# Will this change to a Trainium2 kernel pass its check?

The kernel runs 3 model parts in a row (lintf, moonenc, read2) on the 8 cores of one Trainium2 chip. It is written with Tile and Bass and kept as a source tree under src/, which a build step joins into one file. The check builds it, runs it in the instruction-level simulator with the race detector on, and compares the outputs with a reference. The source before the change passes.

## The change

~~~diff
--- a/src/lintf/finish.py
+++ b/src/lintf/finish.py
@@ -23,14 +23,13 @@
 class Second:
     def __init__(self, k, t, x):
         self.k, self.t, self.x = k, t, x
-    def tensor(self):
-        total(self.k, self.t, 1).then_inc(self.k.e2, 1)
-    def others(self):
+    def copy(self):
         self.k.nc.scalar.copy(self.x[:], self.t.y0[0][:, :416]).then_inc(self.k.e1, 1)
-        self.k.nc.vector.wait_ge(self.k.e2, 1)
-        add(self.k, self.t, 1).then_inc(self.k.e3, 1)
-        self.k.nc.vector.drain()
-    def finish(self, done):
-        done[(self.k.e1, 1)] = [self.x, self.t.y0[0]]
-        done[(self.k.e2, 1)], done[(self.k.e3, 1)] = uses(self.k, self.t, 1)
+    def end(self, done):
+        k = self.k
+        total(k, self.t, 1).then_inc(k.e2, 1)
+        k.nc.vector.wait_ge(k.e2, 1)
+        add(k, self.t, 1).then_inc(k.e3, 1)
+        done[(k.e1, 1)] = [self.x, self.t.y0[0]]
+        done[(k.e2, 1)], done[(k.e3, 1)] = uses(k, self.t, 1)
 
--- a/src/moonenc/enter.py
+++ b/src/moonenc/enter.py
@@ -52,7 +52,7 @@
 def run(k, t, l, rows, beside=None):
     done, c, b = {}, k.const, k.banks
     with k.tc.tile_critical(name=f"moon_enter{l}", done=done):
-        norm.run(k, t, rows[:, :WIDTH], "moonenc_g_a", l, 0, 0, 0, 1 if beside else 17, beside)
+        norm.run(k, t, rows[:, :WIDTH], "moonenc_g_a", l, 0, 0, 0, 8 if beside else 17, beside)
         norm.ready(k, 0, 0)
         project(k, t, l, 0)
         project(k, t, l, 1)
@@ -79,6 +79,6 @@
         done[(k.val, 2)] = [t.hT, weight(t, "w_v", l), b[4], b[5]]
         done[(k.val_a, 2)] = [t.out, b[4], b[5]]
         if beside:
-            beside.finish(done)
+            beside.end(done)
         whole(done)
 
--- a/src/moonenc/norm.py
+++ b/src/moonenc/norm.py
@@ -8,8 +8,6 @@
     norms.stats(k, 0, x, OWN, EPS)
     norms.shift(k, 0, OWN)
     norms.scale(k, 0, t.h[:], x, OWN, nc.vector)
-    if beside:
-        beside.tensor()
     warm.inline(k, PSUM["idle"], idle)
     nc.tensor.wait_ge(k.scaled, 1)
     for g in range(2):
@@ -24,7 +22,7 @@
         put.then_inc((k.flip_a, k.flip_d)[g], 1)
     warm.inline(k, PSUM["idle"], 2)
     if beside:
-        beside.others()
+        beside.copy()
 def ready(k, left_a, left_d):
     k.nc.tensor.wait_ge(k.flip_a, left_a + 1)
     k.nc.tensor.wait_ge(k.flip_d, left_d + 1)
~~~

## Review

The change splits class Second in src/lintf/finish.py into copy and end, and moves the matrix work after the norm in src/moonenc/enter.py. This call opens src/lintf/finish.py: what do total, add and uses touch, and which semaphores do they name?

~~~text
$ cat -n src/lintf/finish.py | sed -n '1,60p'
1	from src.common.arena import PSUM
2	from src.common.core import Alu, whole
3	from src.common.products import product, row_of_ones
4	from src.lintf.config import OWN
5	BANKS = PSUM["lintf.finish"]
6	def total(k, t, c):
7	    cols = slice(512 * c, 512 * c + 512)
8	    parts = [(k.const.ident[:OWN, :OWN], t.part[:, r, cols]) for r in range(8)]
9	    return product(k, k.banks[BANKS[c]][:OWN, :], [row_of_ones(k, OWN, k.const.b_mdown[:, cols]), *parts])
10	def add(k, t, c):
11	    return k.nc.vector.tensor_tensor(t.y0[c][:], k.banks[BANKS[c]][:OWN, :], t.res[:, 512 * c:512 * c + 512], op=Alu.add)
12	def uses(k, t, c):
13	    return [t.part, k.const.ones, k.const.b_mdown, k.const.ident, k.banks[BANKS[c]]], [t.y0[c], t.res, k.banks[BANKS[c]]]
14	def first(k, t):
15	    done = {}
16	    with k.tc.tile_critical(name="lintf_finish", done=done):
17	        total(k, t, 0).then_inc(k.mm, 1)
18	        k.nc.tensor.nop().then_inc(k.pace, 1)
19	        k.nc.vector.wait_ge(k.mm, 1)
20	        add(k, t, 0).then_inc(k.mm_d, 1)
21	        done[(k.mm, 1)], done[(k.mm_d, 1)] = uses(k, t, 0)
22	        whole(done)
23	class Second:
24	    def __init__(self, k, t, x):
25	        self.k, self.t, self.x = k, t, x
26	    def tensor(self):
27	        total(self.k, self.t, 1).then_inc(self.k.e2, 1)
28	    def others(self):
29	        self.k.nc.scalar.copy(self.x[:], self.t.y0[0][:, :416]).then_inc(self.k.e1, 1)
30	        self.k.nc.vector.wait_ge(self.k.e2, 1)
31	        add(self.k, self.t, 1).then_inc(self.k.e3, 1)
32	        self.k.nc.vector.drain()
33	    def finish(self, done):
34	        done[(self.k.e1, 1)] = [self.x, self.t.y0[0]]
35	        done[(self.k.e2, 1)], done[(self.k.e3, 1)] = uses(self.k, self.t, 1)
~~~

The same question extends to the caller: in src/moonenc/enter.py, what runs inside the critical section between norm.run and the new beside.end, and which engine order and completion entries does it set?

~~~text
$ cat -n src/moonenc/enter.py | sed -n '1,80p'
1	from src.common.arena import PSUM
2	from src.common import flips, norms
3	from src.common.core import Alu, whole
4	from src.common.products import product
5	from src.moonenc import norm
6	from src.moonenc.config import HEAD, HEADS, KP, KT, OWN, TURN, WIDTH
7	from src.moonenc.plan import weight
8	BANKS, V_BANKS, FLIP_BANKS = PSUM["moon.k_q"], PSUM["moon.v"], PSUM["moon.heads"]
9	def project(k, t, l, n):
10	    w = weight(t, ("w_k", "w_q")[n], l)
11	    steps = [(t.hT[:KP, kk, :], w[:, kk, :]) for kk in range(KT)]
12	    product(k, k.banks[BANKS[n]][:OWN, :WIDTH], steps).then_inc(k.mm, 1)
13	def values(k, t, l, g):
14	    w = weight(t, "w_v", l)
15	    for j in range(4):
16	        at = HEAD * (4 * g + j)
17	        steps = [(w[:, kk, at:at + HEAD], t.hT[:KP, kk, :]) for kk in range(KT)]
18	        put = product(k, k.banks[V_BANKS[g]][:HEAD, OWN * j:OWN * j + OWN], steps)
19	    put.then_inc(k.val, 1)
20	def keep_values(k, t, g):
21	    k.nc.scalar.wait_ge(k.val, g + 1)
22	    src = k.banks[V_BANKS[g]][:HEAD, :4 * OWN].rearrange("p (h t) -> p h t", h=4)
23	    k.nc.scalar.copy(t.out[:, 4 * g:4 * g + 4, 2, :], src).then_inc(k.val_a, 1)
24	def turn(k, t, n):
25	    nc, z = k.nc, k.banks[BANKS[n]][:OWN, :WIDTH].rearrange("p (h e) -> p h e", h=HEADS)[:, :, :TURN]
26	    hd, shape = (t.hd_k, t.hd_q)[n], [OWN, HEADS, TURN]
27	    by = [t.turn[:, 2 * n + j].rearrange("p h d e -> p h (d e)") for j in range(2)]
28	    nc.vector.wait_ge(k.mm, 1 + n)
29	    for j in range(2):
30	        table = t.tab[:, j:j + 1].rearrange("p o d e -> p o (d e)").to_broadcast(shape)
31	        put = nc.vector.tensor_tensor(by[j], z, table, op=Alu.mult)
32	    put.then_inc(k.low, 1)
33	    nc.vector.drain()
34	    cos, sin = t.turn[:, 2 * n], t.turn[:, 2 * n + 1]
35	    out = hd[:, :, :TURN].rearrange("p h (d e) -> p h d e", e=2)
36	    nc.vector.tensor_tensor(out[:, :, :, 0], cos[:, :, :, 0], sin[:, :, :, 1], op=Alu.subtract)
37	    nc.vector.tensor_tensor(out[:, :, :, 1], cos[:, :, :, 1], sin[:, :, :, 0], op=Alu.add).then_inc(k.top, 1)
38	def rest(k, t, n):
39	    z = k.banks[BANKS[n]][:OWN, :WIDTH].rearrange("p (h e) -> p h e", h=HEADS)
40	    k.nc.scalar.wait_ge(k.low, n + 1)
41	    k.nc.scalar.copy((t.hd_k, t.hd_q)[n][:, :, TURN:], z[:, :, TURN:]).then_inc(k.exp, 1)
42	def flip(k, t, n):
43	    hd = (t.hd_k, t.hd_q)[n]
44	    k.nc.tensor.wait_ge(k.top, n + 1)
45	    k.nc.tensor.wait_ge(k.exp, n + 1)
46	    flips.flip(k, FLIP_BANKS[n], [hd[:, h, :] for h in range(HEADS)], OWN).then_inc(k.flip, 1)
47	def keep(k, t, n):
48	    engine, event = ((k.nc.scalar, k.flip_a), (k.nc.vector, k.flip_d))[n]
49	    engine.wait_ge(k.flip, 3 + n)
50	    src = k.half(FLIP_BANKS[n])[:HEAD, :HEADS * OWN].rearrange("p (h t) -> p h t", h=HEADS)
51	    flips.copy_out(engine, t.out[:, :, n, :], src).then_inc(event, 1)
52	def run(k, t, l, rows, beside=None):
53	    done, c, b = {}, k.const, k.banks
54	    with k.tc.tile_critical(name=f"moon_enter{l}", done=done):
55	        norm.run(k, t, rows[:, :WIDTH], "moonenc_g_a", l, 0, 0, 0, 1 if beside else 17, beside)
56	        norm.ready(k, 0, 0)
57	        project(k, t, l, 0)
58	        project(k, t, l, 1)
59	        values(k, t, l, 0)
60	        turn(k, t, 0)
61	        rest(k, t, 0)
62	        flip(k, t, 0)
63	        values(k, t, l, 1)
64	        turn(k, t, 1)
65	        keep_values(k, t, 0)
66	        keep(k, t, 0)
67	        rest(k, t, 1)
68	        flip(k, t, 1)
69	        keep_values(k, t, 1)
70	        keep(k, t, 1)
71	        norms.finish(k, done, 1, rows)
72	        done[(k.flip, 4)] = [t.h, t.hd_k, t.hd_q, c.ident, b[3], b[5], b[6], b[7]]
73	        done[(k.flip_a, 2)] = [t.hT, c.late_f, t.out, b[3], b[7]]
74	        done[(k.flip_d, 2)] = [t.hT, c.late_f, t.out, b[5], b[6]]
75	        done[(k.mm, 2)] = [t.hT, weight(t, "w_k", l), weight(t, "w_q", l), b[0], b[2]]
76	        done[(k.low, 2)] = [t.tab, b[0], b[2]]
77	        done[(k.top, 2)] = [t.turn, t.hd_k, t.hd_q]
78	        done[(k.exp, 2)] = [t.hd_k, t.hd_q, b[0], b[2]]
79	        done[(k.val, 2)] = [t.hT, weight(t, "w_v", l), b[4], b[5]]
80	        done[(k.val_a, 2)] = [t.out, b[4], b[5]]
~~~

Those lines showed total on tensor with e2, add on vector with e3, and the copy on scalar with e1; the old total preceded the flips and the new one stands at the end of the moon_enter section. Hazards: bank BANKS[1] shared with the moon banks, a lost drain, the counts of e1 to e3, and later slots of part, res and y0. The printed lines of src/lintf/finish.py and src/moonenc/enter.py do not show who else uses e1, e2 and e3 or who builds Second. Which lines of src name these semaphores, Second, or the beside argument?

~~~text
$ grep -rnE '\be[123]\b|Second\(|beside|finish\.(first|Second)' src
src/common/core.py:13:    "e0", "e1", "e2", "e3",
src/common/exchange.py:34:    beside = view(room, other[0])
src/common/exchange.py:35:    arrived(cc, first + 1, gather(cc, first + 1, beside, other[0], "R p n -> S R p n"), room)
src/common/exchange.py:38:    store_rows(k, beside, other[1])
src/moonenc/norm.py:5:def run(k, t, x, gain, l, flipped, left_a, left_d, idle, beside=None):
src/moonenc/norm.py:11:    if beside:
src/moonenc/norm.py:12:        beside.tensor()
src/moonenc/norm.py:26:    if beside:
src/moonenc/norm.py:27:        beside.others()
src/moonenc/layer.py:8:def enter_and_share(k, t, l, rows, beside=None):
src/moonenc/layer.py:10:        enter.run(k, t, l, rows, beside)
src/moonenc/weigh.py:7:    k.nc.tensor.wait_ge(k.e1, 2)
src/moonenc/weigh.py:18:    k.nc.tensor.wait_ge(k.e1, 1)
src/moonenc/enter.py:52:def run(k, t, l, rows, beside=None):
src/moonenc/enter.py:55:        norm.run(k, t, rows[:, :WIDTH], "moonenc_g_a", l, 0, 0, 0, 1 if beside else 17, beside)
src/moonenc/enter.py:81:        if beside:
src/moonenc/enter.py:82:            beside.finish(done)
src/moonenc/scores.py:9:        k.nc.gpsimd.tensor_copy(dst[:HEAD].rearrange("p (r t) -> p r t", r=8), t.got[:HEAD, :, n, :]).then_inc(k.e1, 1)
src/moonenc/attend.py:53:    done[(k.e1, 2)] = [t.got, t.kB, t.vB]
src/read2/readout.py:11:    nc.vector.tensor_copy(t.xK[:].rearrange("p k (r a) -> p k r a", r=8), t.hA[:].rearrange("p r k a -> p k r a")).then_inc(k.e3, 1)
src/read2/readout.py:14:        nc.vector.tensor_scalar(t.hf[:, kk, :], t.xK[:, kk, :], gain[:, kk:kk + 1], None, op0=Alu.mult).then_inc(k.e3, 1)
src/read2/readout.py:18:    put.then_inc(k.e3, 1)
src/read2/readout.py:26:            k.nc.tensor.wait_ge(k.e3, 2 + kk)
src/read2/readout.py:29:        k.nc.tensor.wait_ge(k.e3, 6)
src/read2/readout.py:144:    done[(k.e3, 6)] = [t.hA, t.xK, t.hf, k.const.cols]
src/read2/merge.py:18:    softmax.weights(k, t.wt[:], t.sA[:, :, 0], 1.0, t.tiny[:, 0:1]).then_inc(k.e1, 1)
src/read2/merge.py:19:    nc.vector.wait_ge(k.e1, 1)
src/read2/merge.py:26:    nc.vector.tensor_scalar(t.all[:], t.wt[:], t.tiny[:, 2:3], None, op0=Alu.mult).then_inc(k.e3, 1)
src/read2/merge.py:28:    nc.scalar.wait_ge(k.e3, 1)
src/read2/merge.py:30:        flips.gain_out(nc.vector, t.diag[:, r, :], k.const.ident[:], t.all[:, r:r + 1]).then_inc(k.e2, 1)
src/read2/merge.py:37:            nc.tensor.wait_ge((k.e2, k.mm_a)[r % 2], r // 2 + 1)
src/read2/merge.py:46:        done[(k.e1, 1)] = [t.oA, t.tiny]
src/read2/merge.py:47:        done[(k.e2, 4)] = [t.oA, t.wt, t.all, t.tiny, t.diag, k.const.ident]
src/read2/merge.py:48:        done[(k.e3, 1)] = [t.all]
src/read2/enter.py:11:        nc.scalar.copy(t.x2[:, WIDTH:], x[:OWN, 96:160]).then_inc(k.e1, 1)
src/read2/enter.py:13:        nc.tensor.wait_ge(k.e1, 1)
src/read2/enter.py:18:        done[(k.e1, 1)] = [t.x2, x]
src/lintf/layer.py:34:    return last.Second(k, t, x)
src/lintf/fold.py:8:    engine, event = (k.nc.scalar, k.e2) if n < 4 else (k.nc.vector, k.e3)
src/lintf/fold.py:15:    product(k, k.banks[V][:1, :128], steps).then_inc(k.e1, 1)
(60 lines in all)
~~~

src/lintf/layer.py line 34 builds Second. Which x does it pass, and what runs before moon_enter?

~~~text
$ cat -n src/lintf/layer.py | sed -n '1,40p'
1	from src.common import exchange
2	from src.common.core import BF, whole
3	from src.lintf import attend, fold, mlp, outproj
4	from src.lintf import finish as last
5	def attend_and_share(k, t):
6	    with exchange.open_(k, 1, t.mixA) as cc:
7	        attend.run(k, t)
8	        gain = exchange.scatter(cc, 0, t.mixA[:], t.mixT[:].rearrange("p s i a -> p s (i a)"), "R p S t -> S p R t")
9	        exchange.arrived(cc, 0, gain, t.mixA)
10	def fold_up(k, t):
11	    done = {}
12	    with k.tc.tile_critical(name="lintf_fold", done=done):
13	        fold.up(k, t)
14	        fold.up_uses(k, t, done)
15	        whole(done)
16	def project_and_share(k, t):
17	    with exchange.open_(k, 5, *t.h2A) as cc:
18	        outproj.run(k, t)
19	        gains = {c: exchange.gather(cc, c, t.h2A[c][:], t.h2T[c][:], "R p k t -> S p R k t", sent=4) for c in mlp.ORDER}
20	        for c in mlp.ORDER:
21	            exchange.arrived(cc, c, gains[c], t.h2A[c])
22	        exchange.left(k, cc, 4, 4, *t.h2T)
23	def expand_and_share(k, t):
24	    with exchange.open_(k, 2, t.part) as cc:
25	        mlp.run(k, t)
26	        gain = 0
27	        for i in range(6):
28	            gain += exchange.scatter(cc, 0, t.part[16 * i:16 * i + 16], t.yp[i][:], "R (S a) n -> S a R n", sent=1)
29	        exchange.arrived(cc, 0, gain, t.part)
30	        exchange.left(k, cc, 1, 6, *t.yp)
31	def finish(k, t):
32	    last.first(k, t)
33	def second_half(k, t, x):
34	    return last.Second(k, t, x)
35	def keep_rows(k, t):
36	    rows = k.nc.dram_tensor("y0_mine", [96, 1024], BF)
37	    for c in range(2):
38	        k.nc.sync.dma_start(out=rows[:, 512 * c:512 * c + 512], in_=t.y0[c][:])
39	    return rows
~~~

src/moonenc/layer.py line 8 defines enter_and_share, which passes rows and beside to the entry section. What follows moon_enter there, and does it read x, y0 or another tile whose completion events now come later?

~~~text
$ cat -n src/moonenc/layer.py | sed -n '1,50p'
1	from src.common import exchange
2	from src.moonenc import attend, enter, prepare, tail
3	from src.moonenc.config import HEAD
4	def tables(k, t):
5	    prepare.tables(k, t)
6	def heads(k, t):
7	    prepare.heads(k, t)
8	def enter_and_share(k, t, l, rows, beside=None):
9	    with exchange.open_(k, 1, t.got) as cc:
10	        enter.run(k, t, l, rows, beside)
11	        gain = exchange.scatter(cc, 0, t.got[:HEAD], t.out[:], "R e S n t -> S e R n t")
12	        exchange.arrived(cc, 0, gain, t.got)
13	def attend_and_share(k, t, l):
14	    with exchange.open_(k, 1, t.mixA) as cc:
15	        attend.run(k, t, l)
16	        gain = exchange.scatter(cc, 0, t.mixA[:], t.mixT[:], "R e S t -> S e R t")
17	        exchange.arrived(cc, 0, gain, t.mixA)
18	def finish(k, t, l):
19	    tail.run(k, t, l)
20	def round_rows(k, t):
21	    k.nc.vector.tensor_copy(t.y1[:], t.x[:])
~~~

The memory placement decides whether t.part, t.res and t.y0 of the lintf stage share bytes with the moonenc tiles. This call opens src/common/arena.py: how are tiles placed, and where are the PSUM names placed?

~~~text
$ cat -n src/common/arena.py | sed -n '1,80p'
1	from concourse import mybir
2	BF, F32 = mybir.dt.bfloat16, mybir.dt.float32
3	SIZE = {BF: 2, F32: 4}
4	REGIONS = {
5	    "const": (0, 6400),
6	    "mail": (6400, 3392),
7	    "moon": (9792, 66560),
8	    "table": (76352, 55296),
9	    "flip": (131648, 55296),
10	    "live": (186944, 25888),
11	}
12	TOTAL = 212832
13	BANKS, PAIRED = 8, 4
14	PSUM = {
15	    "lintf.flip": (0, 1, 2, 3),
16	    "lintf.sums": (6, 7, 5),
17	    "lintf.qkv": ((4, 5, 6), (0, 1, 2)),
18	    "lintf.scores": (3, 7, 4, 5),
19	    "lintf.values": (6, 2), "lintf.mix": (0, 1),
20	    "lintf.project": (0, 1), "lintf.norm2": (2, 3),
21	    "lintf.up": (0, 1, 2, 3, 4, 5, 6, 7), "lintf.down": (0, 1, 2, 3),
22	    "lintf.finish": (0, 1),
23	    "moon.norm": (7, 5), "moon.k_q": (0, 2), "moon.v": (4, 5), "moon.heads": (3, 6),
24	    "moon.scores": (0, 1),
25	    "moon.rows": 4, "moon.by_token": 5, "moon.weights": (5, 6, 7),
26	    "moon.values": (0, 2), "moon.mix": (1, 3),
27	    "moon.project": 0, "moon.up": (1, 2, 3), "moon.down": 4,
28	    "read.enter": 0, "read.gate": 0, "read.roots": (1, 5), "read.hid": 2, "read.down": (3, 4),
29	    "read.logits": (0, 1, 2, 3), "read.flip": (4, 5), "read.out": (6, 7), "read.merge": (0, 4),
30	    "table": (0, 1, 2, 3),
31	    "idle": 6,
32	}
33	class Arena:
34	    def __init__(self, nc):
35	        self.nc, self.base, self.placed = nc, -(-nc.sbuf_base // 32) * 32, {}
36	        self.slab = nc.sbuf_tensor("slab", [128, TOTAL // 4], F32)
37	        self.slab.__enter__()
38	    def close(self):
39	        self.slab.__exit__(None, None, None)
40	    def place(self, name, region, at, shape, dtype):
41	        first, size = REGIONS[region]
42	        need = SIZE[dtype]
43	        for n in shape[1:]:
44	            need *= n
45	        assert at % 32 == 0 and at + need <= size, f"{name}: {at} + {need} bytes in {region} ({size})"
46	        assert name not in self.placed, name
47	        self.placed[name] = self.nc.alloc_sbuf_tensor_at(name, list(shape), dtype, offset=self.base + first + at)
48	        return self.placed[name]
49	    def place_all(self, prefix, rows):
50	        out = type(prefix, (), {})()
51	        for name, region, at, shape, dtype in rows:
52	            setattr(out, name, self.place(f"{prefix}_{name}", region, at, shape, dtype))
53	        return out
~~~

src/common/arena.py line 22 places lintf.finish on banks 0 and 1, while lines 23 and 31 put norm, k_q, v, heads and idle on numbers other than 1, so bank 1 is free of the printed moon_enter names. Lines 37 to 53 put each tile at a fixed offset without checking overlap, so two names can share bytes. Now total's read of t.part and add's read of t.res are issued after the moon_enter writes of hT, turn, hd_k, hd_q, out and h. One half of that overlap question lies in the moonenc stage, whose tiles were named at lines 10 to 80 of src/moonenc/enter.py. At which regions and offsets does src/moonenc place h, hT, turn, hd_k, hd_q, out, got and x?

~~~text
$ grep -rnE '\("[A-Za-z0-9_]+", *"(live|mail|flip|table|moon|const)"|place\(|place_all\(' src/moonenc
src/moonenc/plan.py:4:def place(k):
src/moonenc/plan.py:14:    return k.arena.place_all("moon", rows + [
src/moonenc/plan.py:15:        ("pT", "live", 0, (128, 2, 6, 384), BF),
src/moonenc/plan.py:16:        ("turn", "live", 0, (96, 4, 8, 16, 2), F32),
src/moonenc/plan.py:17:        ("out", "live", 4096, (52, 8, 3, 96), BF),
src/moonenc/plan.py:18:        ("vB", "live", 4608, (52, 768), BF),
src/moonenc/plan.py:19:        ("gT", "live", 0, (128, 13, 96), BF),
src/moonenc/plan.py:20:        ("got", "live", 9216, (128, 8, 3, 96), BF),
src/moonenc/plan.py:21:        ("kB", "live", 13824, (128, 768), BF),
src/moonenc/plan.py:22:        ("qB", "live", 15360, (128, 768), BF),
src/moonenc/plan.py:23:        ("V", "live", 16896, (128, 6, 53), BF),
src/moonenc/plan.py:24:        ("mix", "live", 17536, (128, 6, 52), BF),
src/moonenc/plan.py:25:        ("mixT", "live", 18176, (52, 8, 96), BF),
src/moonenc/plan.py:26:        ("hd_k", "live", 17952, (96, 8, 52), BF),
src/moonenc/plan.py:27:        ("hd_q", "live", 18784, (96, 8, 52), BF),
src/moonenc/plan.py:28:        ("mixA", "live", 19712, (52, 8, 96), BF),
src/moonenc/plan.py:29:        ("h", "live", 21248, (96, 416), BF),
src/moonenc/plan.py:30:        ("hT", "live", 22080, (128, 4, 96), BF),
src/moonenc/plan.py:31:        ("x", "live", 22848, (96, 416), F32),
src/moonenc/plan.py:32:        ("nm", "live", 24512, (128, 6), BF),
src/moonenc/plan.py:33:        ("inv", "live", 24544, (128, 6), F32),
src/moonenc/plan.py:34:        ("tab", "live", 24576, (96, 2, 16, 2), F32),
src/moonenc/plan.py:35:        ("raw", "live", 24832, (96, 2, 16), BF),
src/moonenc/plan.py:36:        ("y1", "live", 21248, (96, 416), BF),
~~~

src/moonenc/layer.py line 8 receives beside from a caller not yet printed. Which lines of src call second_half, enter_and_share, finish and keep_rows, and in which order do those stages stand?

~~~text
$ grep -rnE 'second_half|enter_and_share|keep_rows|round_rows|expand_and_share|\by0\b|k\.pace' src
src/schedule.py:36:    lintf.expand_and_share(k, lt)
src/schedule.py:41:    moonenc.enter_and_share(k, mt, 0, lt.y0[0], lintf.second_half(k, lt, mt.x))
src/schedule.py:43:    y0 = lintf.keep_rows(k, lt)
src/schedule.py:50:    moonenc.enter_and_share(k, mt, 1, mt.x)
src/schedule.py:59:    read2.enter_and_share(k, rt, mt.x)
src/schedule.py:61:    moonenc.round_rows(k, mt)
src/schedule.py:67:    halves = [(y0[:, 512 * c:512 * c + 512], outs[0][:, 512 * c:512 * c + 512]) for c in range(2)]
src/common/stream.py:19:                k.nc.sync.wait_ge(k.pace, pace)
src/moonenc/layer.py:8:def enter_and_share(k, t, l, rows, beside=None):
src/moonenc/layer.py:20:def round_rows(k, t):
src/moonenc/outproj.py:9:    nc.tensor.nop().then_inc(k.pace, 1)
src/read2/layer.py:8:def enter_and_share(k, t, x):
src/lintf/layer.py:23:def expand_and_share(k, t):
src/lintf/layer.py:33:def second_half(k, t, x):
src/lintf/layer.py:35:def keep_rows(k, t):
src/lintf/layer.py:38:        k.nc.sync.dma_start(out=rows[:, 512 * c:512 * c + 512], in_=t.y0[c][:])
src/lintf/mlp.py:45:                k.nc.tensor.nop().then_inc(k.pace, 1)
src/lintf/plan.py:34:    t.y0 = [t.y0_0, t.y0_1]
src/lintf/outproj.py:13:            k.nc.tensor.nop().then_inc(k.pace, 1)
src/lintf/finish.py:11:    return k.nc.vector.tensor_tensor(t.y0[c][:], k.banks[BANKS[c]][:OWN, :], t.res[:, 512 * c:512 * c + 512], op=Alu.add)
src/lintf/finish.py:13:    return [t.part, k.const.ones, k.const.b_mdown, k.const.ident, k.banks[BANKS[c]]], [t.y0[c], t.res, k.banks[BANKS[c]]]
src/lintf/finish.py:18:        k.nc.tensor.nop().then_inc(k.pace, 1)
src/lintf/finish.py:29:        self.k.nc.scalar.copy(self.x[:], self.t.y0[0][:, :416]).then_inc(self.k.e1, 1)
src/lintf/finish.py:34:        done[(self.k.e1, 1)] = [self.x, self.t.y0[0]]
~~~

The other half of the overlap question lies in the lintf stage: the offsets of part, res and the y0 tiles were not printed. Where do lines 1 to 40 of src/lintf/plan.py place them, and do they share bytes with hd_q, h or hT?

~~~text
$ cat -n src/lintf/plan.py | sed -n '1,40p'
1	import concourse.bass as bass
2	from src.common.core import BF, F32
3	def place(k):
4	    t = k.arena.place_all("lintf", [
5	        *((f"x{i}", "table", 2048 * i, (128, 1024), BF) for i in range(6)),
6	        ("hT", "table", 12288, (128, 8, 768), BF),
7	        ("w_qkv", "table", 24576, (128, 3, 8, 128), BF),
8	        ("h", "table", 30720, (128, 3, 1024), BF),
9	        ("elu", "table", 36864, (128, 4, 384), F32),
10	        ("w_g", "table", 43008, (128, 3, 8, 128), BF),
11	        ("b_v2", "table", 49664, (1, 128), BF),
12	        ("w_o", "flip", 0, (128, 8, 1024), BF),
13	        ("w_up", "flip", 16384, (128, 8, 512), BF),
14	        ("b_up", "flip", 54272, (128, 4), F32),
15	        ("w_dn", "flip", 24576, (128, 4, 1024), BF),
16	        *((f"h2A{c}", "flip", 32768 + 3072 * c, (128, 8, 2, 96), BF) for c in range(4)),
17	        ("hidT", "flip", 45056, (128, 4, 6, 128), BF),
18	        ("qT", "flip", 51200, (128, 768), BF),
19	        ("kT", "flip", 52736, (128, 768), BF),
20	        ("part", "flip", 0, (96, 8, 1024), BF),
21	        ("sT", "live", 0, (128, 2, 2688), BF),
22	        *((f"yp{i}", "live", 2048 * i, (128, 1024), BF) for i in range(6)),
23	        ("va", "live", 12288, (128, 6, 2, 65), BF),
24	        ("mix", "live", 13856, (128, 6, 128), BF),
25	        ("mixT", "mail", 0, (128, 8, 6, 16), BF),
26	        ("mixA", "mail", 1856, (128, 8, 96), BF),
27	        ("res", "live", 13856, (96, 1024), F32),
28	        *((f"h2T{c}", "mail", 384 * c, (128, 2, 96), BF) for c in range(4)),
29	        ("xr", "live", 21152, (96, 1024), BF),
30	        ("h2", "live", 19616, (96, 1024), BF),
31	        *((f"y0_{c}", "flip", 16384 + 1024 * c, (96, 512), BF) for c in range(2)),
32	    ])
33	    t.x = [getattr(t, f"x{i}") for i in range(6)]
34	    t.y0 = [t.y0_0, t.y0_1]
35	    t.h2A, t.h2T = [t.h2A0, t.h2A1, t.h2A2, t.h2A3], [t.h2T0, t.h2T1, t.h2T2, t.h2T3]
36	    t.yp = [getattr(t, f"yp{i}") for i in range(6)]
37	    return t
38	def first_loads(t, ins):
39	    x = ins["lintf_x"]
40	    loads = [(t.x[i], t.x[i][:], x[128 * i:128 * i + 128, :]) for i in range(6)]
~~~

Res at live 13856 with 96 by 1024 F32 ends at 13856 + 4096 = 17952, where hd_k begins; out ends at 4096 + 4608 = 8704 and turn at 4096, so these stay apart. Of the other tiles in question, h at live 21248 and hd_q from 18784 to 18784 + 8*52*2 = 19616 stay clear of res, and part ends at flip 16384, below y0_1 at 17408; kB, qB, V and mix of moonenc do lie on bytes of res. src/schedule.py line 41 calls the entry with lt.y0[0] as rows and mt.x for the copy, and line 43 stores y0. What stands between lines 1 and 75?

~~~text
$ cat -n src/schedule.py | sed -n '1,80p'
1	from src.common import constants, core, norms, stream, warm
2	from src.lintf import layer as lintf
3	from src.lintf import plan as lintf_plan
4	from src.moonenc import layer as moonenc
5	from src.moonenc import plan as moonenc_plan
6	from src.read2 import layer as read2
7	from src.read2 import plan as read2_plan
8	from src.read2 import table
9	def run(tc, ins, outs):
10	    k = core.Core(tc)
11	    k.const, k.norm = constants.place(k), norms.place(k)
12	    lt, mt, rt = lintf_plan.place(k), moonenc_plan.place(k), read2_plan.place(k)
13	    with tc.manual_schedule():
14	        program(k, lt, mt, rt, ins, outs)
15	    k.close()
16	def program(k, lt, mt, rt, ins, outs):
17	    weights = stream.Stream(k)
18	    tables = read2_plan.table_loads(rt, ins)
19	    weights.vectors("load_vectors", constants.early_loads(k.const, ins))
20	    n = weights.run("load_first", 0, lintf_plan.first_loads(lt, ins), queues=2)
21	    pid = k.nc.sync.partition_id()
22	    norms.prepare(k)
23	    constants.prepare(k)
24	    n = weights.run("load_lintf", n, lintf_plan.later_loads(lt, ins) + moonenc_plan.qkvo_loads(mt, ins, 0))
25	    small = lintf_plan.own_loads(lt, ins, pid) + constants.late_loads(k.const, ins) + moonenc_plan.angle_loads(mt, ins, pid)
26	    n = weights.run("load_small", n, small)
27	    lintf.attend_and_share(k, lt)
28	    warm.run(k, 3, 5)
29	    constants.turn_late(k)
30	    lintf.fold_up(k, lt)
31	    lintf.project_and_share(k, lt)
32	    warm.run(k, 4, 10)
33	    up, dn = moonenc_plan.mlp_loads(mt, ins, 0)[:2], moonenc_plan.mlp_loads(mt, ins, 0)[2:]
34	    n = weights.run("load_moon0", n, up, pace=1)
35	    n = weights.run("load_table2", n, dn + tables[2:4], pace=2)
36	    lintf.expand_and_share(k, lt)
37	    table.run(k, rt, 2)
38	    moonenc.tables(k, mt)
39	    lintf.finish(k, lt)
40	    n = weights.run("load_table4", n, tables[4:], pace=3)
41	    moonenc.enter_and_share(k, mt, 0, lt.y0[0], lintf.second_half(k, lt, mt.x))
42	    moonenc.heads(k, mt)
43	    y0 = lintf.keep_rows(k, lt)
44	    table.run(k, rt, 3)
45	    warm.run(k, 4, 5)
46	    moonenc.attend_and_share(k, mt, 0)
47	    warm.run(k, 4, 18)
48	    moonenc.finish(k, mt, 0)
49	    n = weights.run("load_moon1", n, moonenc_plan.loads(mt, ins, 1) + tables[:2], pace=4)
50	    moonenc.enter_and_share(k, mt, 1, mt.x)
51	    table.run(k, rt, 4)
52	    warm.run(k, 4, 5)
53	    moonenc.attend_and_share(k, mt, 1)
54	    table.run(k, rt, 5)
55	    warm.run(k, 4, 4)
56	    moonenc.finish(k, mt, 1)
57	    n = weights.run("load_read", n, read2_plan.mlp_loads(rt, ins), pace=5)
58	    read2.fold(k, rt)
59	    read2.enter_and_share(k, rt, mt.x)
60	    read2.clear(k, rt)
61	    moonenc.round_rows(k, mt)
62	    table.run(k, rt, 0)
63	    read2.gate_and_share(k, rt)
64	    table.run(k, rt, 1)
65	    read2.sum_and_share(k, rt)
66	    warm.run(k, 4, 16)
67	    halves = [(y0[:, 512 * c:512 * c + 512], outs[0][:, 512 * c:512 * c + 512]) for c in range(2)]
68	    read2.read_and_share(k, rt, halves, (mt.y1[:], outs[1]))
69	    warm.run(k, 2, 26)
70	    read2.finish(k, rt, outs[2])
~~~

src/schedule.py line 42 calls moonenc.heads after enter_and_share, which leads to prepare.heads at src/moonenc/layer.py line 7, and V at live 16896 lies on bytes of res at 13856 to 17952. Which engine of src/moonenc/prepare.py writes which tile there, and does its section list that tile?

~~~text
$ cat -n src/moonenc/prepare.py | sed -n '1,60p'
1	from src.common.core import whole
2	from src.moonenc.config import HEAD, KP, MAX_ROW
3	def tables(k, t):
4	    nc, done = k.nc, {}
5	    with k.tc.tile_critical(name="moon_tables", done=done):
6	        for j in range(2):
7	            for e in range(2):
8	                put = nc.gpsimd.tensor_copy(t.tab[:, j, :, e], t.raw[:, j, :])
9	        put.then_inc(k.e0, 1)
10	        nc.gpsimd.wait_ge(k.e0, 1)
11	        nc.gpsimd.memset(t.hT[96:, 3, :], 1.0).then_inc(k.e0, 1)
12	        nc.gpsimd.wait_ge(k.e0, 2)
13	        for rows in (slice(32, 64), slice(64, 128)):
14	            nc.gpsimd.memset(t.got[rows, :, 0, :], 0.0).then_inc(k.e0, 1)
15	        done[(k.e0, 4)] = [t.tab, t.raw, t.hT, t.got]
16	        whole(done)
17	def heads(k, t):
18	    nc, done = k.nc, {}
19	    with k.tc.tile_critical(name="moon_heads", done=done):
20	        nc.gpsimd.memset(t.V[:, :, HEAD:HEAD + 1], 1.0).then_inc(k.e0, 1)
21	        nc.gpsimd.wait_ge(k.e0, 1)
22	        for rows in (t.qB, t.kB):
23	            nc.gpsimd.memset(rows[32:64, :], 0.0).then_inc(k.e0, 1)
24	            nc.gpsimd.wait_ge(k.e0, 2 if rows is t.qB else 4)
25	            nc.gpsimd.memset(rows[64:, :], 0.0).then_inc(k.e0, 1)
26	        nc.gpsimd.wait_ge(k.e0, 5)
27	        nc.gpsimd.memset(t.kB[MAX_ROW:MAX_ROW + 1, :], 1.0).then_inc(k.e0, 1)
28	        done[(k.e0, 6)] = [t.V, t.kB, t.qB]
29	        whole(done)
30	assert KP >= 96
~~~

prepare.heads writes V, qB and kB on gpsimd with its section listing them. Bank 1 is next used by table.run. Does src/read2/table.py list its banks in done, and which waits inside it concern e2, e3 or bank 1?

~~~text
$ cat -n src/read2/table.py | sed -n '1,50p'
1	from src.common.arena import PSUM
2	from src.common.core import whole
3	def flip(k, t, q, b, base):
4	    if b >= 4:
5	        k.nc.tensor.wait_ge((k.flip_a, k.flip_d)[b % 2], b // 2 - 1)
6	    bank = k.half(base + b % 4)
7	    for kk in range(4):
8	        put = k.nc.tensor.transpose(bank[:, 128 * kk:128 * kk + 128], t.tab[q][:, b, 128 * kk:128 * kk + 128], k.const.ident[:])
9	    put.then_inc(k.flip, 1)
10	def keep(k, t, q, b, base):
11	    engine, event = ((k.nc.scalar, k.flip_a), (k.nc.vector, k.flip_d))[b % 2]
12	    engine.wait_ge(k.flip, b + 1)
13	    src = k.half(base + b % 4)[:, :512].rearrange("p (k v) -> p k v", k=4)
14	    (engine.tensor_copy if b % 2 else engine.copy)(t.wide[q][:, :, 128 * b:128 * b + 128], src).then_inc(event, 1)
15	def last(k, t, q, base):
16	    nc, bank = k.nc, k.half(base)
17	    nc.tensor.wait_ge(k.flip_a, 3)
18	    for b in range(4):
19	        for g in range(2):
20	            put = nc.tensor.transpose(bank[64 * g:64 * g + 64, 128 * b:128 * b + 128], t.tab[q][:, 4 * g + b, 512:], k.const.ident[:])
21	    put.then_inc(k.flip, 1)
22	    nc.scalar.wait_ge(k.flip, 9)
23	    nc.scalar.copy(t.last[q][:], bank[:, :512]).then_inc(k.flip_a, 1)
24	def run(k, t, q):
25	    done, b, base = {}, k.banks, PSUM["table"][0]
26	    with k.tc.tile_critical(name=f"table{q}", done=done):
27	        for n in range(8):
28	            flip(k, t, q, n, base)
29	            keep(k, t, q, n, base)
30	        last(k, t, q, base)
31	        done[(k.flip, 9)] = [t.tab[q], k.const.ident, *b[base:base + 4]]
32	        done[(k.flip_a, 5)] = [t.wide[q], t.last[q], b[base], b[base + 2]]
33	        done[(k.flip_d, 4)] = [t.wide[q], b[base + 1], b[base + 3]]
34	        whole(done)
~~~

src/read2/table.py lines 31 to 33 list banks 0 to 3. The hazards named were bytes, bank 1, lost drain and counts; the remote reuse of part was not traced beyond the printed plans. Does the check agree?

## Verdict

1. The change moves total (tensor, e2), the vector wait and add (e3) from norm.run to the end of moon_enter, drops a drain and issues 8 idle products instead of 1. The scalar copy (e1) stays.
2. Bytes: res is live 13856 to 13856 + 4096 = 17952; hd_k starts there, turn ends at 4096, out at 8704, got at 9216 + 4608 = 13824. part ends at flip 16384, y0_1 at 18432. Apart from add's own write of y0_1, nothing written in moon_enter meets them.
3. Bank 1: arena.py lines 22, 23 and 31 give the section 7, 5, 0, 2, 4, 3 and 6 besides. The next user printed is table.run(3), whose section lists banks 0 to 3.
4. Order: tensor reaches total after flip(1), which needs top and exp; vector gives top before keep(1), then waits for e2. No cycle.
5. Drain: turn has its own drain at line 33; the vector instructions after the old drain read no result of add.
6. Counts: end still stands before whole(done) and lists e1, e2, e3 at 1; e3 follows the wait on e2.
7. Later users: heads writes V, qB and kB over res on gpsimd; keep_rows reads y0. Tile puts the writes of heads and the read of y0_1 behind e3, the latter likely at some cost in time. Pace is untouched.
8. The weightiest risk, late reads of res and part, comes out safe.

Forecast: passes.

## The check

~~~text
tile_stack_lintf_moonenc_read2.py: 46 modules, 1891 lines
Relative error of output 0 in the simulator: 3.289e-03
Relative error of output 1 in the simulator: 3.937e-03
Relative error of output 2 in the simulator: 1.011e-02
1 passed
~~~

## What the pass rests on

The verdict passed. The safety now rests most on res ending at live 17952 where hd_k begins, since add reads res after turn writes hd_k. This call asks which lines of lib/concourse produce the message on bytes last written through another tensor, and so what a shared range would trigger.

~~~text
$ grep -rnE 'potentially conflicting with' lib/concourse
(nothing)
~~~

The width of the turned part of each head decides which columns of hd_k turn writes on vector and which rest writes on scalar, and res has further users. Which lines of src name TURN, hd_k or t.res?

~~~text
$ grep -rnE '\bTURN\b|hd_k|\bt\.res\b' src
src/moonenc/config.py:6:TURN = 32
src/moonenc/plan.py:26:        ("hd_k", "live", 17952, (96, 8, 52), BF),
src/moonenc/enter.py:6:from src.moonenc.config import HEAD, HEADS, KP, KT, OWN, TURN, WIDTH
src/moonenc/enter.py:25:    nc, z = k.nc, k.banks[BANKS[n]][:OWN, :WIDTH].rearrange("p (h e) -> p h e", h=HEADS)[:, :, :TURN]
src/moonenc/enter.py:26:    hd, shape = (t.hd_k, t.hd_q)[n], [OWN, HEADS, TURN]
src/moonenc/enter.py:35:    out = hd[:, :, :TURN].rearrange("p h (d e) -> p h d e", e=2)
src/moonenc/enter.py:41:    k.nc.scalar.copy((t.hd_k, t.hd_q)[n][:, :, TURN:], z[:, :, TURN:]).then_inc(k.exp, 1)
src/moonenc/enter.py:43:    hd = (t.hd_k, t.hd_q)[n]
src/moonenc/enter.py:72:        done[(k.flip, 4)] = [t.h, t.hd_k, t.hd_q, c.ident, b[3], b[5], b[6], b[7]]
src/moonenc/enter.py:77:        done[(k.top, 2)] = [t.turn, t.hd_k, t.hd_q]
src/moonenc/enter.py:78:        done[(k.exp, 2)] = [t.hd_k, t.hd_q, b[0], b[2]]
src/read2/layer.py:31:    k.nc.scalar.dma_start(out=out[:, :], in_=t.res[:])
src/read2/merge.py:42:        nc.scalar.copy(t.res[:, :512], b[BANKS[0]][:]).then_inc(k.mm_a, 1)
src/read2/merge.py:44:        nc.vector.tensor_copy(t.res[:, 512:], b[BANKS[1]][:, :WIDTH - 512]).then_inc(k.mm_d, 1)
src/read2/merge.py:50:        done[(k.mm_a, 5)] = [t.diag, t.all, k.const.ident, t.res, b[BANKS[0]]]
src/read2/merge.py:51:        done[(k.mm_d, 1)] = [t.res, b[BANKS[1]]]
src/lintf/outproj.py:18:        k.nc.vector.tensor_tensor(t.res[:, cols], k.banks[BANKS[c]][:OWN, :], t.xr[:, cols], op=Alu.add).then_inc(k.mm_d, 1)
src/lintf/outproj.py:20:        norms.piece(k, 0, c, t.res[:, cols], OWN)
src/lintf/outproj.py:25:    norms.scale(k, 0, t.h2[:, :512], t.res[:, :512], OWN, nc.scalar)
src/lintf/outproj.py:27:    nc.vector.tensor_scalar(t.h2[:, 512:], t.res[:, 512:], n.root[:OWN, 0:1], n.shift[:OWN, 0:1],
src/lintf/outproj.py:50:        norms.finish(k, done, 1, t.res)
src/lintf/outproj.py:52:        done[(k.mm_d, 2)] = [t.xr, t.res, b[0], b[1]]
src/lintf/outproj.py:53:        done[(k.e0, 1)] = [t.res, t.h2, k.norm.root, k.norm.shift]
src/lintf/finish.py:11:    return k.nc.vector.tensor_tensor(t.y0[c][:], k.banks[BANKS[c]][:OWN, :], t.res[:, 512 * c:512 * c + 512], op=Alu.add)
src/lintf/finish.py:13:    return [t.part, k.const.ones, k.const.b_mdown, k.const.ident, k.banks[BANKS[c]]], [t.y0[c], t.res, k.banks[BANKS[c]]]
~~~

The lib grep gave no line on that message, so its origin stays unseen. The src grep gave TURN = 32 and lists, in src/moonenc/enter.py, line 35 (the view through which lines 36 and 37, printed earlier, write hd_k) and the hd_k write at line 41, and also the late res read at line 11 of src/lintf/finish.py. What does the check report if hd_k starts 32 bytes lower?

Second.end reads res (live 13856 to 17952) on vector after turn has written hd_k, which is placed exactly at 17952. The two tiles share no byte. With hd_k at 17920, its first 32 bytes are the last 8 F32 columns of res. Turn for n = 0 writes those 16 BF elements of head 0, and add for c = 1 then reads columns 512 to 1023. The vector order fixes this sequence, and Tile orders no two aliases within one body, so add should read bytes that now belong to hd_k.

~~~diff
--- a/src/moonenc/plan.py
+++ b/src/moonenc/plan.py
@@ -23,7 +23,7 @@
         ("V", "live", 16896, (128, 6, 53), BF),
         ("mix", "live", 17536, (128, 6, 52), BF),
         ("mixT", "live", 18176, (52, 8, 96), BF),
-        ("hd_k", "live", 17952, (96, 8, 52), BF),
+        ("hd_k", "live", 17920, (96, 8, 52), BF),
         ("hd_q", "live", 18784, (96, 8, 52), BF),
         ("mixA", "live", 19712, (52, 8, 96), BF),
         ("h", "live", 21248, (96, 416), BF),
~~~

Bad read: the build goes through, and the simulator stops at line 11 of src/lintf/finish.py because add reads bytes of lintf_res that were last written through moon_hd_k; no race is reported first.

~~~text
tile_stack_lintf_moonenc_read2.py: 46 modules, 1891 lines
E   concourse.bass_interp.WorkerFailure: Worker process crashed during simulation: 1 (exit code 1), 2 (exit code 1), 3 (exit code 1), 4 (exit code 1), 5 (exit code 1), 6 (exit code 1), 7 (exit code 1), 8 (exit code 1)
E   Worker 1 raised RuntimeError: Attempt to read data for sbuf tensor timed_kernel/lintf_res_147 (id: 60) accessed memory that's potentially conflicting with
E     - timed_kernel/moon_hd_k_181 (debug: Some(OpDebugInfo(OpDebugInfoData { op_name: None, tensorizer_id: None, filename: Some("tile_stack_lintf_moonenc_read2.py"), lineno: Some(50), bass_funcname: Some("common_arena__Arena.place"), kernel_name: Some("test_tile_stack_lintf_moonenc_read2:timed_kernel"), 
E    [len(self.mem_ids) = 154]
E   caused by RuntimeError: in instruction I-1526: OpDebugInfo(OpDebugInfoData { op_name: None, tensorizer_id: None, filename: Some("tile_stack_lintf_moonenc_read2.py"), lineno: Some(774), bass_funcname: Some("lintf_finish__add"), kernel_name: Some("test_tile_stack_lintf_moonenc_read2:timed_kernel"), 
E   (The other workers' errors are in this exception's `raised`, and on stderr.)
1 failed
~~~

## Why

The changed kernel passes. Called from src/moonenc/enter.py, Second.end in src/lintf/finish.py issues total and add after turn and rest, which write hd_k. The late add finds its input in res untouched by hd_k, because res occupies live bytes 13856 to 17952 and hd_k starts at 17952. Total writes bank 1, which src/common/arena.py gives to none of moon.norm, moon.k_q, moon.v, moon.heads and idle, and add follows the vector wait on e2. Moving only hd_k, to 17920, made the check stop in lintf_finish__add, at a read of lintf_res potentially conflicting with moon_hd_k. That run bears out the byte boundary; the runs do not isolate bank 1, the wait on e2 or the removed drain. To carry away: both passing versions kept res and hd_k on separate bytes, while a 32-byte overlap, with add issued after turn, failed.

Read before the verdict: src/lintf/finish.py:1-60, src/moonenc/enter.py:1-80, src/lintf/layer.py:1-40, src/moonenc/layer.py:1-50, src/common/arena.py:1-80, src/lintf/plan.py:1-40, src/schedule.py:1-80, src/moonenc/prepare.py:1-60, src/read2/table.py:1-50.
